# Will this change to a Trainium2 kernel pass its check?

The kernel runs 3 model parts in a row (swinl, fnetl, tinyllama) on the 8 cores of one Trainium2 chip. It is written with Tile and Bass and kept as a source tree under src/, which a build step joins into one file. The check builds it, runs it in the instruction-level simulator with the race detector on, and compares the outputs with a reference. The source before the change passes.

## The change

~~~diff
--- a/src/common/exchange.py
+++ b/src/common/exchange.py
@@ -29,4 +29,6 @@
         self._send(name, out, mine, None, rearrange="R (S p) n -> S (R p) n")
     def slices(self, name, mine):
         self._send(name, self.kn[name][:], mine, None, rearrange="R p S f -> S p R f")
+    def columns(self, name, mine):
+        self._send(name, self.kn[name][:], mine, None, repeat="R p j f -> S p j R f")
 
--- a/src/common/newton.py
+++ b/src/common/newton.py
@@ -11,4 +11,11 @@
         nc.vector.scalar_tensor_tensor(t, y, x, y, ALU.mult, ALU.mult)
         nc.vector.tensor_scalar(t, t, -0.5, 1.5, ALU.mult, ALU.add)
         nc.vector.tensor_tensor(y, y, t, ALU.mult)
+def wide(nc, y, x, t):
+    guess(nc, y, x)
+    for _ in range(3):
+        nc.vector.tensor_tensor(t, y, y, ALU.mult)
+        nc.vector.tensor_tensor(t, t, x, ALU.mult)
+        nc.vector.tensor_scalar(t, t, -0.5, 1.5, ALU.mult, ALU.add)
+        nc.vector.tensor_tensor(y, y, t, ALU.mult)
 
--- a/src/common/stream.py
+++ b/src/common/stream.py
@@ -6,13 +6,14 @@
         self.sems = [kn.tc.alloc_semaphore(f"stream{i}") for i in range(RING)]
         self.scratch = kn.nc.dram_tensor("stream_gate", [16, 2], mybir.dt.bfloat16)
         self.gates = 0
-    def issue(self, loads):
+    def issue(self, loads, queue=None):
+        queue = queue or self.kn.nc.sync
         for tile, parts, *more in loads:
             sem = self.sems[self.count % RING]
             self.count += 1
             with self.kn.tc.tile_critical(done={(sem, 16 * len(parts)): [tile[:], *more]}):
                 for out, src in parts:
-                    self.kn.nc.sync.dma_start(out=out, in_=src).then_inc(sem, 16)
+                    queue.dma_start(out=out, in_=src).then_inc(sem, 16)
     def gate(self, tile):
         self.kn.nc.sync.dma_start(out=self.scratch[self.gates : self.gates + 1, :], in_=tile[0:1, 0:2])
         self.gates += 1
--- a/src/common/vectors.py
+++ b/src/common/vectors.py
@@ -29,6 +29,6 @@
     evac.copy(nc, "v", cols[:, :n], ps[:])
     return views(kn, cols, names)
 def runs(kn, loaded, cols, names):
-    kn.nc.gpsimd.tensor_copy(cols[:], loaded[:])
+    kn.nc.vector.tensor_copy(cols[:], loaded[:])
     return views(kn, cols, names)
 
--- a/src/fnetl/norms.py
+++ b/src/fnetl/norms.py
@@ -1,6 +1,7 @@
+from src.common import newton
 from src.common.kinds import ACT, ALU, F32, P
 from src.common.norm import rsqrt
-from src.fnetl.config import CH, KT, LAST
+from src.fnetl.config import CH, EPS, KT, LAST
 WIDTH = {"last": CH, "rest": LAST}
 def center(kn, part, bank, square):
     nc, w, v = kn.nc, WIDTH[part], kn["v_" + part]
@@ -21,4 +22,20 @@
     r = kn.new("r_" + part)
     rsqrt(nc, r[:], ps[:], kn["eps6"][:])
     nc.vector.tensor_tensor(kn.new("n_" + part)[:], kn["c_" + part][:], r[:].unsqueeze(1).broadcast_to([P, KT, w]), ALU.mult)
+def scale_rest(kn, banks):
+    nc, part, r, diag = kn.nc, "rest", kn.new("r_rest"), kn.new("r_diag")
+    chunks = LAST // CH
+    ps = kn.psum("var_ps", [CH, chunks], F32, banks[0])
+    for c in range(chunks):
+        for k in range(KT):
+            nc.tensor.matmul(ps[:, c : c + 1], kn["sq_rest"][:, k, c * CH : (c + 1) * CH], kn["mean_w"][:, 0:1], start=k == 0, stop=k == KT - 1)
+    x, y, t = (r[:, i * chunks : (i + 1) * chunks] for i in range(3))
+    nc.vector.tensor_scalar(x, ps[:], EPS, None, ALU.add)
+    newton.wide(nc, y, x, t)
+    for c in range(chunks):
+        nc.vector.tensor_scalar(diag[:, c, :], kn["ident"][:CH, :CH], y[:, c : c + 1], None, ALU.mult)
+    wide = kn.psum("scale_ps", [P, LAST], F32, banks[1])
+    for c in range(chunks):
+        nc.tensor.matmul(wide[:, c * CH : (c + 1) * CH], kn["ones_f32"][:], diag[:, c, :], start=True, stop=True)
+    nc.vector.tensor_tensor(kn.new("n_" + part)[:], kn["c_" + part][:], wide[:].unsqueeze(1).broadcast_to([P, KT, LAST]), ALU.mult)
 
--- a/src/fnetl/out.py
+++ b/src/fnetl/out.py
@@ -3,10 +3,9 @@
     for j in range(4):
         src = kn["quad_rest"][32 * j : 32 * j + SH].rearrange("p c f -> p (c f)")
         kn.ex.gather(f"quad_all{j}", src)
-def y1_rest(kn):
+def y1_rest(kn, queues):
     for j in range(4):
         for c in range(3):
             dst = kn.outs[1][c * CH : (c + 1) * CH, j * QUAD : (j + 1) * QUAD].rearrange("(r p) f -> p r f", p=SH)
-            queue = kn.nc.sync if (j + c) % 2 == 0 else kn.nc.scalar
-            queue.dma_start(out=dst, in_=kn[f"quad_all{j}"][:, :, c * QUAD : (c + 1) * QUAD])
+            queues[(j + c) % len(queues)].dma_start(out=dst, in_=kn[f"quad_all{j}"][:, :, c * QUAD : (c + 1) * QUAD])
 
--- a/src/fnetl/plan.py
+++ b/src/fnetl/plan.py
@@ -14,9 +14,9 @@
     "f_bcol": ([P, KT], BF16, "f_dft", "f_dft"),
     "f_bias": ([P, FT], F32, "f_dft", "t_down"),
     "diag": ([P, KT, P], BF16, "f_dft", "t_down"),
-    "mean_w": ([P, P], BF16, "s_mlp", "t_mid"),
-    "sel": ([98, 32], BF16, "s_mlp", "end"),
-    "quad_mean": ([P, P], F32, "s_mlp", "end"),
+    "mean_w": ([P, P], BF16, "start", "t_up"),
+    "sel": ([98, 32], BF16, "start", "end"),
+    "quad_mean": ([P, P], F32, "start", "end"),
     "quad_g": ([P, 2, QUAD], BF16, "start", "end"),
     "g_last": ([P, 2, CH], BF16, "f_dft", "f_dft"),
     "xT_last": ([P, CH], BF16, "f_dft", "f_dft"),
@@ -33,9 +33,11 @@
     "sq_last": ([P, KT, CH], BF16, "f_norm", "f_norm"),
     "sq_rest": ([P, KT, LAST], BF16, "f_sum", "t_up"),
     "r_last": ([P, CH], F32, "f_norm", "f_norm"),
-    "r_rest": ([P, LAST], F32, "f_sum", "t_up"),
+    "r_rest": ([CH, 9], F32, "t_up", "t_up"),
+    "r_diag": ([CH, 3, CH], F32, "t_up", "t_up"),
+    "ones_f32": ([CH, P], F32, "start", "t_up"),
     "n_last": ([P, KT, CH], BF16, "f_norm", "f_mlp"),
-    "n_rest": ([P, KT, LAST], BF16, "f_sum", "t_down"),
+    "n_rest": ([P, KT, LAST], BF16, "t_up", "t_down"),
     "hid_last": ([P, FT, CH], BF16, "f_mlp", "f_mlp"),
     "hid_rest": ([P, FT, LAST], BF16, "t_mid", "t_down"),
     "quad_rest": ([P, 3, QUAD], BF16, "t_rest", "end"),
@@ -48,6 +50,6 @@
     PLAN[f"q_mv{_i}"] = ([P, 8], F32, "f_sum" if _last else "t_rest", "f_sum" if _last else "t_rest")
     PLAN[f"q_n{_i}"] = ([P, QUAD], F32, "f_sum" if _last else "t_rest", "f_sum" if _last else "t_rest")
     PLAN[f"quad_all{_i}"] = ([SH, CORES, 3 * QUAD], BF16, "t_rest", "end")
-PLAN["sel_wide"] = ([CH, CORES, SH], F32, "s_mlp", "s_mlp")
-PLAN["quad_wide"] = ([P, 7, P], F32, "s_mlp", "s_mlp")
+PLAN["sel_wide"] = ([CH, CORES, SH], F32, "start", "s_attn")
+PLAN["quad_wide"] = ([P, 7, P], F32, "start", "s_attn")
 
--- a/src/fnetl/prep.py
+++ b/src/fnetl/prep.py
@@ -4,6 +4,7 @@
 def constants(kn):
     nc = kn.nc
     nc.vector.memset(kn.new("mean_w")[:], 1.0 / D)
+    nc.vector.memset(kn.new("ones_f32")[:], 1.0)
     sel, wide = kn.new("sel"), kn.new("sel_wide")
     nc.vector.memset(sel[:], 0.0)
     nc.gpsimd.memset(wide[:], 1.0)
--- a/src/schedule.py
+++ b/src/schedule.py
@@ -15,9 +15,10 @@
 from src.tinyllama import plan as t_plan
 PHASES = (
     ["spread0", "spread1", "spread2", "late_all"],
-    ["early_all", "late_got0", "late_got1", "late_got2", "g_all_last", "v_last", "g_all_rest", *(f"early_got{r}" for r in range(4)), "got3", "zT", "v_rest"],
-    ["x_rows", "hid_all0", "hid_all1", "early_got4", "got0", "got1", "got2", "y2"],
-    ["y0_rows", *(f"quad_all{j}" for j in range(4))],
+    ["early_all", "late_got0", "late_got1", "late_got2", "g_all_last", "v_last", "g_all_rest"]
+    + ["early_got0", "early_got1", "got3", "v_rest", "early_got2", "zT", "early_got3", "early_got4"],
+    ["hid_all0", "hid_all1", "y0_rows", "x_rows", "got0", "got1", "y2", "got2"],
+    [f"quad_all{j}" for j in range(4)],
 )
 PLAN = {**consts.PLAN, **warm.PLAN, **s_plan.PLAN, **f_plan.PLAN, **t_plan.PLAN}
 def run(tc, ins, outs):
@@ -35,45 +36,49 @@
     warm.make(kn)
     warm.spin(kn, 10, 7)
     ex.open(PHASES[0])
-    s_load.late_small(kn)
     stream.issue(s_load.weights(kn, ("w_k", "w_q")))
     swinl.begin(kn)
-    warm.spin(kn, 8, 7)
-    stream.issue(s_load.bias(kn, 0))
+    warm.spin(kn, 6, 7)
     stream.issue(s_load.weights(kn, ("w_v",)))
     stream.issue(s_load.bias(kn, 1))
     stream.issue(s_load.bias(kn, 2))
     stream.issue(s_load.spread_tokens(kn))
     stream.issue(s_load.weights(kn, ("w_o", "w_up", "w_down")))
+    s_load.late_small(kn)
     spread.perm(kn)
     spread.slides(kn)
     spread.sel16(kn)
     f_load.small(kn)
     t_load.small(kn)
+    prep.constants(kn)
     stream.issue(f_load.weights(kn))
-    stream.issue(t_load.gate_up(kn))
-    stream.issue(t_load.down(kn))
+    gate_up_loads = t_load.gate_up(kn)
+    stream.issue(gate_up_loads[:4])
     swinl.attention(kn)
+    stream.gate(kn["late_all"][:, 0, :])
+    stream.issue(gate_up_loads[4:6])
+    ex.open(PHASES[1])
     proj.early(kn)
     tables.use(kn, tables.GELU)
-    ex.open(PHASES[1])
+    proj.send_early(kn)
     f_load.bias_rows(kn, (3,))
-    proj.send_early(kn)
-    prep.constants(kn)
-    warm.spin(kn, 16, 5)
+    prep.columns(kn)
+    t_load.columns(kn)
+    warm.spin(kn, 10, 5)
+    prep.fold(kn, 6)
+    dft.negate_sin(kn)
     swinl.late(kn)
-    swinl.early_up(kn, (0, 3))
-    swinl.late_sum(kn)
-    dft.negate_sin(kn)
+    fold.unit(kn, 0, 0, "gsgs")
+    swinl.late_sum(kn, [lambda: swinl.early_up(kn, (0, 3), (0,)), lambda: swinl.early_up(kn, (0, 3), (1,))])
     dft.tokens(kn, "last", (1, 2, 3))
+    fold.unit(kn, 1, 0, "gsgs")
+    swinl.early_up(kn, (0, 3), (2,))
     swinl.early_up(kn, (3, 5))
     tables.use(kn, tables.LN_EXP)
-    prep.columns(kn)
-    t_load.columns(kn)
-    fold.unit(kn, 0, 0, "gsgs")
     dft.features(kn, "last", 4)
-    prep.fold(kn, 5)
-    fold.unit(kn, 1, 0, "gsgs")
+    stream.gate(kn["v_last"][:, 0, :])
+    stream.issue(gate_up_loads[6:])
+    stream.issue(t_load.down(kn))
     dft.tokens(kn, "rest", (1, 2, 3), behind="v_last")
     norms.center(kn, "last", 0, "s")
     swinl.early_down(kn, 0, (6, 7))
@@ -86,48 +91,51 @@
     tables.use(kn, tables.LN_EXP)
     fold.unit(kn, 0, 1, "gsgs")
     dft.features(kn, "rest", 1)
-    swinl.early_down(kn, 2, (2, 3))
     ps = sums.total(kn, 3, 0)
     sums.norm(kn, 3, ps, 7, kn.new("z_own")[:], tables=True)
+    swinl.early_down(kn, 2, (2, 3))
     handover.send(kn, 7)
+    tables.use(kn, tables.SILU)
     fold.unit(kn, 1, 1, "gsgs")
     swinl.early_down(kn, 3, (5, 6))
+    swinl.early_down(kn, 4, (3, 4))
+    ex.open(PHASES[2])
     gate_up.begin(kn)
     gate_up.in_order(kn)
     norms.center(kn, "rest", 7, "v")
     ps0 = gate_up.matmuls(kn, 0)
     gate_up.mean_square(kn)
-    ex.open(PHASES[2])
-    norms.scale(kn, "rest", 5)
-    tables.use(kn, tables.SILU)
     gate_up.hidden(kn, 0, ps0)
-    s_sums.send_rows_late(kn)
     ps1 = gate_up.matmuls(kn, 1)
     gate_up.turn_and_send(kn, 0)
     gate_up.hidden(kn, 1, ps1)
     gate_up.turn_and_send(kn, 1)
     tables.use(kn, tables.GELU)
+    norms.scale_rest(kn, (0, 1))
+    s_sums.early(kn, (2, 3), "vs")
+    s_sums.send_rows_early(kn)
+    s_sums.send_rows_late(kn)
     f_load.bias_rows(kn, (0, 1, 2))
-    swinl.early_down(kn, 4, (0, 1))
-    f_mlp.up(kn, "rest", (2, 3))
-    for ch in range(3):
-        f_mlp.down(kn, "rest", ch, kn.new(f"part{ch}"), ((0, 1), (2, 3), (4, 5))[ch], "vs")
-        sums.send(kn, ch)
+    f_mlp.up(kn, "rest", (4, 5))
+    f_mlp.down(kn, "rest", 0, kn.new("part0"), (0, 1), "vs")
+    sums.send(kn, 0)
     y2 = down.begin(kn)
     down.half(kn, y2, 0)
+    f_mlp.down(kn, "rest", 1, kn.new("part1"), (2, 3), "vs")
+    sums.send(kn, 1)
     down.half(kn, y2, 1)
     down.finish(kn, y2)
+    f_mlp.down(kn, "rest", 2, kn.new("part2"), (4, 5), "vs")
+    sums.send(kn, 2)
+    s_sums.rows_early(kn, kn.nc.sync)
+    s_sums.rows_late(kn, kn.nc.scalar)
+    handover.y1_rows(kn, 0, "s")
     ex.open(PHASES[3])
     kn.new("quad_rest")
     for ch in range(3):
         ps = sums.total(kn, ch, 1 + ch)
         sums.norm(kn, ch, ps, 4, kn["quad_rest"][:, ch, :])
     out.send_rest(kn)
-    s_sums.early(kn, (5, 6), "vs")
-    s_sums.send_rows_early(kn)
-    handover.y1_rows(kn, 0, "s")
-    s_sums.rows_late(kn)
-    out.y1_rest(kn)
-    s_sums.rows_early(kn)
+    out.y1_rest(kn, (kn.nc.sync, kn.nc.scalar))
     ex.close()
 
--- a/src/swinl/layer.py
+++ b/src/swinl/layer.py
@@ -1,12 +1,13 @@
 from src.common import vectors, warm
 from src.common.kinds import F32, P
-from src.swinl import mlp, norms, order, proj, qkv, sums
+from src.swinl import load, mlp, norms, order, proj, qkv, sums
 from src.swinl.attention import Attention
 from src.swinl.config import BLOCKS, BLOCKS2, FT, LATE, RUNS, RUNS2
 def begin(kn):
     cols = vectors.runs(kn, kn["s_run"], kn.new("s_runs"), RUNS)
     norms.first_stats(kn)
     norms.first_turn(kn, cols)
+    kn.stream.issue(load.bias(kn, 0), kn.nc.scalar)
     kn.s_cols = vectors.blocks(kn, kn["s_rows"], kn.new("s_cols"), BLOCKS, 7)
     qkv.begin(kn)
 def attention(kn):
@@ -27,13 +28,15 @@
         out = kn.new(f"late_part{r}")
         mlp.down(kn, "late", r, out, ((5, 0), (1, 2), (3, 4))[r], "vs")
         mlp.send_late(kn, r, out)
-def late_sum(kn):
+def late_sum(kn, between):
     ps = kn.psum("x_ps", [P, LATE, P], F32, 5)
     kn.new("x")
     for r in range(LATE):
         sums.late(kn, r, ps, "v")
-def early_up(kn, tiles):
-    for m in range(FT):
+        if r < len(between):
+            between[r]()
+def early_up(kn, tiles, ms=range(FT)):
+    for m in ms:
         mlp.up(kn, "early", tiles, m, (6, 7, 0)[m])
 def early_down(kn, r, banks):
     out = kn.new(f"early_part{r}")
--- a/src/swinl/load.py
+++ b/src/swinl/load.py
@@ -16,13 +16,13 @@
     return [(x, [(x[r * SH : (r + 1) * SH, :], kn.ins["swinl_x"][bass.ds(kn.pid * SH + r * P, SH), :]) for r in range(CORES)])]
 def small(kn):
     q = kn.nc.scalar
-    vectors.load_runs(kn, q, kn.new("s_run"), RUNS)
     first = BIAS_ZERO - (P - 1) - kn.half * OWN
     table = kn.new("table")
     for a in range(3):
         for i in range(2):
             src = bass.AP(kn.ins["swinl_pos_bias"], first + (8 * a + 4 * i) * BIAS_ROW, [[BIAS_ROW, 4], [1, BIAS_SPAN]])
             q.dma_start(out=table[4 * a : 4 * a + 4, i, :], in_=src)
+    vectors.load_runs(kn, q, kn.new("s_run"), RUNS)
     vectors.load_blocks(kn, q, kn.new("s_rows"), BLOCKS)
 def late_small(kn):
     q = kn.nc.gpsimd
--- a/src/swinl/plan.py
+++ b/src/swinl/plan.py
@@ -13,20 +13,20 @@
     "pb1": ([P, UNITS // 3, WINDOW, 2], BF16, "start", "s_attn"),
     "pb2": ([P, UNITS // 3, WINDOW, 2], BF16, "start", "s_attn"),
     "w_up": ([P, KT, FF], BF16, "start", "f_mlp"),
-    "w_down": ([P, FT, D], BF16, "start", "t_mid"),
+    "w_down": ([P, FT, D], BF16, "start", "t_up"),
     "perm": ([P, P], BF16, "start", "s_proj"),
-    "perm_early": ([P, 96], BF16, "start", "t_rest"),
-    "slide": ([P, SLIDE], BF16, "start", "s_norm"),
+    "perm_early": ([P, 96], BF16, "start", "t_up"),
+    "slide": ([P, SLIDE], BF16, "start", "s_attn"),
     "own_slide": ([P, P], BF16, "start", "t_up"),
     "table": ([UNITS, 2, BIAS_SPAN], BF16, "start", "s_attn"),
     "pairs": ([UNITS, BIAS_SPAN, 2], BF16, "start", "s_attn"),
     "b_down": ([P, D], BF16, "start", "s_proj"),
-    "sel16": ([P, 2, 32], BF16, "start", "t_rest"),
-    "sel16_wide": ([P, CORES, SH], F32, "start", "s_norm"),
+    "sel16": ([P, 2, 32], BF16, "start", "t_up"),
+    "sel16_wide": ([P, CORES, SH], F32, "start", "s_attn"),
     "s_rows": ([12, P], BF16, "start", "s_attn"),
     "s_rows2": ([6, P], BF16, "start", "s_attn"),
     "s_run": ([P, 12], BF16, "start", "s_norm"),
-    "s_run2": ([P, 15], BF16, "start", "s_norm"),
+    "s_run2": ([P, 15], BF16, "start", "s_attn"),
     "s_cols": ([P, 12], F32, "start", "s_attn"),
     "s_cols2": ([P, 6], F32, "start", "s_attn"),
     "s_runs": ([P, 12], F32, "start", "s_norm"),
@@ -39,20 +39,20 @@
     "kT": ([P, KT, WINDOW], BF16, "s_attn", "s_attn"),
     "v": ([P, 2, HEADS, DIM + 1], BF16, "s_attn", "s_attn"),
     "mixT": ([P, KT, P], BF16, "s_attn", "s_proj"),
-    "x1b": ([P, D], BF16, "s_proj", "t_rest"),
+    "x1b": ([P, D], BF16, "s_proj", "t_up"),
     "h2": ([P, D], BF16, "s_proj", "s_proj"),
     "h2_late": ([P, KT, LATE * SH], BF16, "s_proj", "s_mlp"),
     "h2_early": ([P, KT, EARLY * SH], BF16, "s_proj", "f_dft"),
     "late_all": ([P, CORES, KT * LATE * SH], BF16, "start", "s_mlp"),
     "early_all": ([P, CORES, KT * EARLY * SH], BF16, "s_proj", "f_mlp"),
     "hid_late": ([P, FT, LATE * P], BF16, "s_mlp", "s_mlp"),
-    "hid_early": ([P, FT, EARLY * P], BF16, "s_mlp", "t_mid"),
+    "hid_early": ([P, FT, EARLY * P], BF16, "s_mlp", "t_up"),
     "x": ([P, LATE, P], BF16, "s_mlp", "end"),
     "bn": ([P, 3, 2, 6], F32, "s_norm", "s_proj"),
     "mv": ([P, 3, 4], F32, "s_norm", "s_proj"),
-    "x_rows": ([P, CORES, LATE * P], BF16, "t_up", "end"),
-    "y0_rows": ([EARLY * SH, CORES, D], BF16, "t_rest", "end"),
-    "y0_early": ([EARLY * SH, D], BF16, "t_rest", "end"),
+    "x_rows": ([P, LATE, CORES, P], BF16, "t_up", "end"),
+    "y0_rows": ([EARLY * SH, CORES, D], BF16, "t_up", "end"),
+    "y0_early": ([EARLY * SH, D], BF16, "t_up", "end"),
 }
 for _i in range(E_RING):
     PLAN[f"e{_i}"] = ([P, 2, WINDOW], BF16, "s_attn", "s_attn")
@@ -66,6 +66,6 @@
     PLAN[f"late_part{_i}"] = ([P, WIDE], BF16, "s_mlp", "f_dft")
     PLAN[f"late_got{_i}"] = ([P, CORES, P], BF16, "s_proj", "s_mlp")
 for _i in range(EARLY):
-    PLAN[f"early_part{_i}"] = ([P, D], BF16, "f_norm", "t_mid")
-    PLAN[f"early_got{_i}"] = ([P, D], BF16, "s_proj" if _i < 4 else "t_up", "t_rest")
+    PLAN[f"early_part{_i}"] = ([P, D], BF16, "s_mlp", "t_up")
+    PLAN[f"early_got{_i}"] = ([P, D], BF16, "s_proj", "t_up")
 
--- a/src/swinl/sums.py
+++ b/src/swinl/sums.py
@@ -17,15 +17,14 @@
         evac.copy(nc, engines[n], out[:, a:b], ps[: EARLY * SH, :])
 def send_rows_early(kn):
     kn.ex.gather("y0_rows", kn["y0_early"][:])
-def rows_early(kn):
+def rows_early(kn, queue):
     dst = kn.outs[0][: EARLY * P, :].rearrange("(r s i) f -> r i s f", r=EARLY, i=SH)
     for r in range(EARLY):
-        kn.nc.sync.dma_start(out=dst[r], in_=kn["y0_rows"][SH * r : SH * (r + 1)])
+        queue.dma_start(out=dst[r], in_=kn["y0_rows"][SH * r : SH * (r + 1)])
 def send_rows_late(kn):
-    kn.ex.gather("x_rows", kn["x"][:].rearrange("p r f -> p (r f)"))
-def rows_late(kn):
+    kn.ex.columns("x_rows", kn["x"][:])
+def rows_late(kn, queue):
     for r in range(LATE):
         first = (EARLY + r) * P
-        dst = kn.outs[0][first : first + P, :].rearrange("p (c f) -> p c f", f=P)
-        kn.nc.sync.dma_start(out=dst, in_=kn["x_rows"][:, : D // P, r * P : (r + 1) * P])
+        queue.dma_start(out=kn.outs[0][first : first + P, :], in_=kn["x_rows"][:, r, : D // P, :].rearrange("p c f -> p (c f)"))
 
~~~

## Review

The diff moves many PLAN lifetimes and reorders the calls in src/schedule.py, and its hunks begin at line 15. The question is which phase marks run between these calls, and in which order the exchanges open and send.

~~~text
$ cat -n src/schedule.py | sed -n '1,80p'
1	from contextlib import ExitStack
2	from src.common import consts, tables, warm
3	from src.common.context import Kernel
4	from src.fnetl import dft, norms, out, prep, sums
5	from src.fnetl import load as f_load
6	from src.fnetl import mlp as f_mlp
7	from src.fnetl import plan as f_plan
8	from src.swinl import layer as swinl
9	from src.swinl import proj, spread
10	from src.swinl import load as s_load
11	from src.swinl import plan as s_plan
12	from src.swinl import sums as s_sums
13	from src.tinyllama import down, fold, gate_up, handover
14	from src.tinyllama import load as t_load
15	from src.tinyllama import plan as t_plan
16	PHASES = (
17	    ["spread0", "spread1", "spread2", "late_all"],
18	    ["early_all", "late_got0", "late_got1", "late_got2", "g_all_last", "v_last", "g_all_rest", *(f"early_got{r}" for r in range(4)), "got3", "zT", "v_rest"],
19	    ["x_rows", "hid_all0", "hid_all1", "early_got4", "got0", "got1", "got2", "y2"],
20	    ["y0_rows", *(f"quad_all{j}" for j in range(4))],
21	)
22	PLAN = {**consts.PLAN, **warm.PLAN, **s_plan.PLAN, **f_plan.PLAN, **t_plan.PLAN}
23	def run(tc, ins, outs):
24	    with ExitStack() as stack:
25	        kn = Kernel(tc, ins, outs, stack, PLAN)
26	        stack.enter_context(tc.manual_schedule())
27	        stages(kn)
28	def stages(kn):
29	    stream, ex = kn.stream, kn.ex
30	    tables.use(kn, tables.LN_EXP)
31	    stream.issue(s_load.tokens(kn))
32	    s_load.small(kn)
33	    consts.make(kn)
34	    s_load.bias_table(kn)
35	    warm.make(kn)
36	    warm.spin(kn, 10, 7)
37	    ex.open(PHASES[0])
38	    s_load.late_small(kn)
39	    stream.issue(s_load.weights(kn, ("w_k", "w_q")))
40	    swinl.begin(kn)
41	    warm.spin(kn, 8, 7)
42	    stream.issue(s_load.bias(kn, 0))
43	    stream.issue(s_load.weights(kn, ("w_v",)))
44	    stream.issue(s_load.bias(kn, 1))
45	    stream.issue(s_load.bias(kn, 2))
46	    stream.issue(s_load.spread_tokens(kn))
47	    stream.issue(s_load.weights(kn, ("w_o", "w_up", "w_down")))
48	    spread.perm(kn)
49	    spread.slides(kn)
50	    spread.sel16(kn)
51	    f_load.small(kn)
52	    t_load.small(kn)
53	    stream.issue(f_load.weights(kn))
54	    stream.issue(t_load.gate_up(kn))
55	    stream.issue(t_load.down(kn))
56	    swinl.attention(kn)
57	    proj.early(kn)
58	    tables.use(kn, tables.GELU)
59	    ex.open(PHASES[1])
60	    f_load.bias_rows(kn, (3,))
61	    proj.send_early(kn)
62	    prep.constants(kn)
63	    warm.spin(kn, 16, 5)
64	    swinl.late(kn)
65	    swinl.early_up(kn, (0, 3))
66	    swinl.late_sum(kn)
67	    dft.negate_sin(kn)
68	    dft.tokens(kn, "last", (1, 2, 3))
69	    swinl.early_up(kn, (3, 5))
70	    tables.use(kn, tables.LN_EXP)
71	    prep.columns(kn)
72	    t_load.columns(kn)
73	    fold.unit(kn, 0, 0, "gsgs")
74	    dft.features(kn, "last", 4)
75	    prep.fold(kn, 5)
76	    fold.unit(kn, 1, 0, "gsgs")
77	    dft.tokens(kn, "rest", (1, 2, 3), behind="v_last")
78	    norms.center(kn, "last", 0, "s")
79	    swinl.early_down(kn, 0, (6, 7))
80	    norms.scale(kn, "last", 5)
~~~

Lines 1-80 of src/schedule.py show the order of the calls and of the exchange lists, but no phase marks: Kernel receives PLAN at line 25 and the stage names do not appear. The question, following from the PLAN entries in the diff, is where strings such as s_norm and t_up are turned into addresses, and where PLAN is used.

~~~text
$ grep -rnE '"s_norm"|"t_mid"|STAGES|Arena|arena|def (new|psum|open|close|place)|alloc_|add_dep|\.stages' src/common
src/common/stages.py:1:STAGES = (
src/common/stages.py:2:    "start", "s_norm", "s_attn", "s_proj", "s_mlp",
src/common/stages.py:3:    "f_dft", "f_norm", "f_mlp", "f_sum", "t_up", "t_mid", "t_down", "t_rest", "end",
src/common/stages.py:6:    return STAGES.index(stage)
src/common/arena.py:3:from src.common.stages import index
src/common/arena.py:12:def place(plan):
src/common/arena.py:29:class Arena:
src/common/arena.py:33:        self.sbuf = stack.enter_context(tc.tile_pool(name="arena", bufs=1))
src/common/arena.py:40:    def psum(self, name, shape, dtype, bank):
src/common/stream.py:6:        self.sems = [kn.tc.alloc_semaphore(f"stream{i}") for i in range(RING)]
src/common/exchange.py:7:    def open(self, names):
src/common/exchange.py:16:    def close(self):
src/common/context.py:1:from src.common.arena import Arena
src/common/context.py:7:        self.arena = Arena(tc, stack, plan)
src/common/context.py:11:    def new(self, name):
src/common/context.py:12:        self.t[name] = self.arena[name]
src/common/context.py:16:    def psum(self, name, shape, dtype, bank):
src/common/context.py:17:        return self.arena.psum(name, shape, dtype, bank)
~~~

The grep showed that stages are listed in src/common/stages.py and that src/common/arena.py:12 places PLAN and line 40 gives out PSUM banks. The question is how arena.py packs tiles whose stages do not overlap, whether all tiles are handed out from one tile or as separate tiles, and what happens when space runs out.

~~~text
$ cat -n src/common/arena.py | sed -n '1,60p'
1	import concourse.bass as bass
2	from concourse import mybir
3	from src.common.stages import index
4	SBUF_BYTES = 208 * 1024 - 512
5	BANK_BYTES = 2048
6	ALIGN = 64
7	def nbytes(shape, dtype):
8	    n = mybir.dt.size(dtype)
9	    for d in shape[1:]:
10	        n *= d
11	    return -(-n // ALIGN) * ALIGN
12	def place(plan):
13	    todo = sorted(plan, key=lambda n: (index(plan[n][2]), -nbytes(*plan[n][:2])))
14	    done, where, top = [], {}, 0
15	    for name in todo:
16	        shape, dtype, first, last = plan[name]
17	        size, a, b = nbytes(shape, dtype), index(first), index(last)
18	        taken = sorted((o, o + s) for o, s, x, y in done if x <= b and a <= y)
19	        at = 0
20	        for lo, hi in taken:
21	            if at + size <= lo:
22	                break
23	            at = max(at, hi)
24	        done.append((at, size, a, b))
25	        where[name] = at
26	        top = max(top, at + size)
27	    assert top <= SBUF_BYTES, f"the plan needs {top} bytes per partition, {SBUF_BYTES} are there"
28	    return where, top
29	class Arena:
30	    def __init__(self, tc, stack, plan):
31	        self.plan = plan
32	        self.where, self.top = place(plan)
33	        self.sbuf = stack.enter_context(tc.tile_pool(name="arena", bufs=1))
34	        self.banks = stack.enter_context(tc.tile_pool(name="banks", bufs=1, space=bass.MemoryType.PSUM))
35	        self.count = 0
36	    def __getitem__(self, name):
37	        shape, dtype, _, _ = self.plan[name]
38	        self.count += 1
39	        return self.sbuf.tile(shape, dtype, name=f"{name}_{self.count}", offset=self.where[name])
40	    def psum(self, name, shape, dtype, bank):
41	        assert 0 <= bank < 8
42	        self.count += 1
43	        return self.banks.tile(shape, dtype, name=f"{name}_{self.count}", offset=bank * BANK_BYTES)
~~~

Lines 12-28 of src/common/arena.py can give two tiles the same bytes when their stage ranges do not meet; stages are plan strings and line 39 allocates at a fixed offset. The diff calls prep.columns and prep.fold before swinl.late, while f_bias and diag stay at f_dft. The question is which tiles src/fnetl/prep.py creates and reads, and which bank it takes.

~~~text
$ cat -n src/fnetl/prep.py | sed -n '1,60p'
1	from src.common import vectors
2	from src.common.kinds import ALU, CORES, F32, P, X
3	from src.fnetl.config import BLOCKS, CH, D, FT, KT, RUNS, SH
4	def constants(kn):
5	    nc = kn.nc
6	    nc.vector.memset(kn.new("mean_w")[:], 1.0 / D)
7	    sel, wide = kn.new("sel"), kn.new("sel_wide")
8	    nc.vector.memset(sel[:], 0.0)
9	    nc.gpsimd.memset(wide[:], 1.0)
10	    nc.gpsimd.affine_select(wide[:], wide[:], [[-SH, CORES], [-1, SH]], ALU.is_equal, 0.0, base=0, channel_multiplier=1)
11	    with nc.allow_low_precision("0 or 1"):
12	        nc.vector.tensor_reduce(sel[:CH, :SH], wide[:].rearrange("p r t -> p t r"), X, ALU.add)
13	    nc.vector.memset(sel[96:98, :SH], 1.0)
14	    quad, q4 = kn.new("quad_mean"), kn.new("quad_wide")
15	    nc.gpsimd.memset(q4[:], 0.25)
16	    for d in range(7):
17	        nc.gpsimd.affine_select(q4[:, d, :], q4[:, d, :], [[-1, P]], ALU.is_equal, 0.0, base=32 * (d - 3), channel_multiplier=1)
18	    nc.vector.tensor_reduce(quad[:], q4[:].rearrange("p d j -> p j d"), X, ALU.add)
19	def columns(kn):
20	    nc = kn.nc
21	    kn.f_cols = vectors.blocks(kn, kn["f_rows"], kn.new("f_cols"), BLOCKS, 7)
22	    kn.f_runs = vectors.runs(kn, kn["f_run"], kn.new("f_runs"), RUNS)
23	    nc.vector.tensor_copy(kn.new("f_bcol")[:], kn.f_cols["fnetl_b_a0"])
24	    diag = kn.new("diag")
25	    for k in range(KT):
26	        nc.vector.tensor_scalar(diag[:, k, :], kn["ident"][:], kn.f_cols["fnetl_g_a0"][:, k : k + 1], 1.0 / CORES, ALU.mult, ALU.mult)
27	def fold(kn, bank):
28	    nc, up = kn.nc, kn["f_up"]
29	    ps = kn.psum("fold_ps", [P, FT], F32, bank)
30	    for m in range(FT):
31	        for k in range(KT):
32	            nc.tensor.matmul(ps[:, m : m + 1], up[:, k, m::FT], kn["f_bcol"][:, k : k + 1], start=k == 0, stop=k == KT - 1)
33	    nc.vector.tensor_tensor(kn.new("f_bias")[:], ps[:], kn.f_runs["fnetl_b_m0up"], ALU.add)
34	    for k in range(KT):
35	        nc.vector.tensor_scalar(up[:, k, :], up[:, k, :], kn.f_cols["fnetl_g_a0"][:, k : k + 1], None, ALU.mult)
~~~

prep.columns creates f_cols, f_runs, f_bcol and diag, and prep.fold creates f_bias and scales f_up in place; the diff runs both before swinl.late. constants creates sel_wide and quad_wide, which its PLAN hunk moves to start through s_attn. The question, from those names, is the exact size and stage range of each in src/fnetl/plan.py.

~~~text
$ cat -n src/fnetl/plan.py | sed -n '1,54p'
1	from src.common.kinds import BF16, CORES, F32, P
2	from src.fnetl.config import CH, D, FF, FT, KT, LAST, QUAD, SH, TOK, TT
3	PLAN = {
4	    "cd0": ([P, KT, P], BF16, "start", "f_sum"),
5	    "cd1": ([P, KT, P], BF16, "start", "f_sum"),
6	    "ct0": ([P, TT, TOK], BF16, "start", "f_norm"),
7	    "ct1": ([P, TT, TOK], BF16, "start", "f_norm"),
8	    "f_up": ([P, KT, FF], BF16, "start", "t_down"),
9	    "f_down": ([P, FT, D], BF16, "start", "t_down"),
10	    "f_run": ([P, FT], BF16, "start", "f_dft"),
11	    "f_runs": ([P, FT], F32, "f_dft", "f_norm"),
12	    "f_rows": ([16, P], BF16, "start", "f_dft"),
13	    "f_cols": ([P, 16], F32, "f_dft", "f_norm"),
14	    "f_bcol": ([P, KT], BF16, "f_dft", "f_dft"),
15	    "f_bias": ([P, FT], F32, "f_dft", "t_down"),
16	    "diag": ([P, KT, P], BF16, "f_dft", "t_down"),
17	    "mean_w": ([P, P], BF16, "s_mlp", "t_mid"),
18	    "sel": ([98, 32], BF16, "s_mlp", "end"),
19	    "quad_mean": ([P, P], F32, "s_mlp", "end"),
20	    "quad_g": ([P, 2, QUAD], BF16, "start", "end"),
21	    "g_last": ([P, 2, CH], BF16, "f_dft", "f_dft"),
22	    "xT_last": ([P, CH], BF16, "f_dft", "f_dft"),
23	    "g_all_last": ([P, CORES, 2 * CH], BF16, "s_proj", "f_dft"),
24	    "vT_last": ([P, CH], BF16, "f_dft", "f_norm"),
25	    "g_rest": ([P, 2, LAST], BF16, "f_norm", "f_mlp"),
26	    "xT_rest": ([P, LAST], BF16, "f_norm", "f_sum"),
27	    "g_all_rest": ([P, CORES, 2 * LAST], BF16, "s_proj", "f_sum"),
28	    "vT_rest": ([P, LAST], BF16, "f_sum", "t_up"),
29	    "v_last": ([P, KT, CH], BF16, "s_proj", "f_norm"),
30	    "v_rest": ([P, KT, LAST], BF16, "s_proj", "t_up"),
31	    "c_last": ([P, KT, CH], BF16, "f_norm", "f_norm"),
32	    "c_rest": ([P, KT, LAST], BF16, "f_sum", "t_up"),
33	    "sq_last": ([P, KT, CH], BF16, "f_norm", "f_norm"),
34	    "sq_rest": ([P, KT, LAST], BF16, "f_sum", "t_up"),
35	    "r_last": ([P, CH], F32, "f_norm", "f_norm"),
36	    "r_rest": ([P, LAST], F32, "f_sum", "t_up"),
37	    "n_last": ([P, KT, CH], BF16, "f_norm", "f_mlp"),
38	    "n_rest": ([P, KT, LAST], BF16, "f_sum", "t_down"),
39	    "hid_last": ([P, FT, CH], BF16, "f_mlp", "f_mlp"),
40	    "hid_rest": ([P, FT, LAST], BF16, "t_mid", "t_down"),
41	    "quad_rest": ([P, 3, QUAD], BF16, "t_rest", "end"),
42	}
43	for _i in range(4):
44	    _last = _i == 3
45	    PLAN[f"part{_i}"] = ([CH, D], BF16, "f_mlp" if _last else "t_down", "f_sum" if _last else "t_rest")
46	    PLAN[f"got{_i}"] = ([98, D], BF16, "s_proj" if _last else "t_up", "f_sum" if _last else "t_rest")
47	    PLAN[f"q_bn{_i}"] = ([P, 6], F32, "f_sum" if _last else "t_rest", "f_sum" if _last else "t_rest")
48	    PLAN[f"q_mv{_i}"] = ([P, 8], F32, "f_sum" if _last else "t_rest", "f_sum" if _last else "t_rest")
49	    PLAN[f"q_n{_i}"] = ([P, QUAD], F32, "f_sum" if _last else "t_rest", "f_sum" if _last else "t_rest")
50	    PLAN[f"quad_all{_i}"] = ([SH, CORES, 3 * QUAD], BF16, "t_rest", "end")
51	PLAN["sel_wide"] = ([CH, CORES, SH], F32, "s_mlp", "s_mlp")
52	PLAN["quad_wide"] = ([P, 7, P], F32, "s_mlp", "s_mlp")
~~~

In src/fnetl/plan.py, f_runs, f_cols, f_bcol, diag and f_bias begin at f_dft, so arena.py line 18 may place them on tiles that end at s_mlp. Open hazard: prep.columns and prep.fold now write these before swinl.late and late_sum. The question, from the diff's s_mlp entries, is which swinl tiles end at s_mlp and how large each swinl tile is.

~~~text
$ cat -n src/swinl/plan.py | sed -n '1,72p'
1	from src.common.kinds import BF16, CORES, F32, P
2	from src.swinl.config import BIAS_SPAN, D, DIM, EARLY, FF, FT, HEADS, KT, LATE, OWN, SH, SLIDE, UNITS, WIDE, WINDOW
3	E_RING, T_RING = 4, 3
4	PLAN = {
5	    "x_win0": ([P, D], BF16, "start", "s_norm"),
6	    "x_win1": ([P, D], BF16, "start", "s_norm"),
7	    "x_mine": ([P, D], BF16, "start", "s_proj"),
8	    "w_q": ([P, KT, D], BF16, "start", "s_attn"),
9	    "w_k": ([P, KT, D], BF16, "start", "s_attn"),
10	    "w_v": ([P, KT, D], BF16, "start", "s_attn"),
11	    "w_o": ([P, KT, D], BF16, "start", "s_proj"),
12	    "pb0": ([P, UNITS // 3, WINDOW, 2], BF16, "start", "s_attn"),
13	    "pb1": ([P, UNITS // 3, WINDOW, 2], BF16, "start", "s_attn"),
14	    "pb2": ([P, UNITS // 3, WINDOW, 2], BF16, "start", "s_attn"),
15	    "w_up": ([P, KT, FF], BF16, "start", "f_mlp"),
16	    "w_down": ([P, FT, D], BF16, "start", "t_mid"),
17	    "perm": ([P, P], BF16, "start", "s_proj"),
18	    "perm_early": ([P, 96], BF16, "start", "t_rest"),
19	    "slide": ([P, SLIDE], BF16, "start", "s_norm"),
20	    "own_slide": ([P, P], BF16, "start", "t_up"),
21	    "table": ([UNITS, 2, BIAS_SPAN], BF16, "start", "s_attn"),
22	    "pairs": ([UNITS, BIAS_SPAN, 2], BF16, "start", "s_attn"),
23	    "b_down": ([P, D], BF16, "start", "s_proj"),
24	    "sel16": ([P, 2, 32], BF16, "start", "t_rest"),
25	    "sel16_wide": ([P, CORES, SH], F32, "start", "s_norm"),
26	    "s_rows": ([12, P], BF16, "start", "s_attn"),
27	    "s_rows2": ([6, P], BF16, "start", "s_attn"),
28	    "s_run": ([P, 12], BF16, "start", "s_norm"),
29	    "s_run2": ([P, 15], BF16, "start", "s_norm"),
30	    "s_cols": ([P, 12], F32, "start", "s_attn"),
31	    "s_cols2": ([P, 6], F32, "start", "s_attn"),
32	    "s_runs": ([P, 12], F32, "start", "s_norm"),
33	    "s_runs2": ([P, 15], F32, "start", "f_mlp"),
34	    "s_flat": ([1, D], BF16, "start", "s_proj"),
35	    "h0": ([P, D], BF16, "s_norm", "s_norm"),
36	    "h1": ([P, D], BF16, "s_norm", "s_norm"),
37	    "hT": ([P, KT, WINDOW], BF16, "s_norm", "s_attn"),
38	    "qT": ([P, KT, OWN], BF16, "s_attn", "s_attn"),
39	    "kT": ([P, KT, WINDOW], BF16, "s_attn", "s_attn"),
40	    "v": ([P, 2, HEADS, DIM + 1], BF16, "s_attn", "s_attn"),
41	    "mixT": ([P, KT, P], BF16, "s_attn", "s_proj"),
42	    "x1b": ([P, D], BF16, "s_proj", "t_rest"),
43	    "h2": ([P, D], BF16, "s_proj", "s_proj"),
44	    "h2_late": ([P, KT, LATE * SH], BF16, "s_proj", "s_mlp"),
45	    "h2_early": ([P, KT, EARLY * SH], BF16, "s_proj", "f_dft"),
46	    "late_all": ([P, CORES, KT * LATE * SH], BF16, "start", "s_mlp"),
47	    "early_all": ([P, CORES, KT * EARLY * SH], BF16, "s_proj", "f_mlp"),
48	    "hid_late": ([P, FT, LATE * P], BF16, "s_mlp", "s_mlp"),
49	    "hid_early": ([P, FT, EARLY * P], BF16, "s_mlp", "t_mid"),
50	    "x": ([P, LATE, P], BF16, "s_mlp", "end"),
51	    "bn": ([P, 3, 2, 6], F32, "s_norm", "s_proj"),
52	    "mv": ([P, 3, 4], F32, "s_norm", "s_proj"),
53	    "x_rows": ([P, CORES, LATE * P], BF16, "t_up", "end"),
54	    "y0_rows": ([EARLY * SH, CORES, D], BF16, "t_rest", "end"),
55	    "y0_early": ([EARLY * SH, D], BF16, "t_rest", "end"),
56	}
57	for _i in range(E_RING):
58	    PLAN[f"e{_i}"] = ([P, 2, WINDOW], BF16, "s_attn", "s_attn")
59	    PLAN[f"top{_i}"] = ([P, 2], F32, "s_attn", "s_attn")
60	for _i in range(T_RING):
61	    PLAN[f"eT{_i}"] = ([P, 2, 2, P], BF16, "s_attn", "s_attn")
62	    PLAN[f"inv{_i}"] = ([P, 8], F32, "s_attn", "s_attn")
63	    PLAN[f"mix{_i}"] = ([P, 256], BF16, "s_attn", "s_proj")
64	    PLAN[f"spread{_i}"] = ([P, 256], BF16, "start", "s_proj")
65	for _i in range(LATE):
66	    PLAN[f"late_part{_i}"] = ([P, WIDE], BF16, "s_mlp", "f_dft")
67	    PLAN[f"late_got{_i}"] = ([P, CORES, P], BF16, "s_proj", "s_mlp")
68	for _i in range(EARLY):
69	    PLAN[f"early_part{_i}"] = ([P, D], BF16, "f_norm", "t_mid")
70	    PLAN[f"early_got{_i}"] = ([P, D], BF16, "s_proj" if _i < 4 else "t_up", "t_rest")
~~~

The entries of the plans are given in sizes, which arena.py lines 7-11 turn into bytes. The question is which numbers stand behind KT, FT, FF, LATE, EARLY, SH, LAST, CH, D and the others.

~~~text
$ grep -rnE '^[A-Z][A-Z0-9_]*(, [A-Z][A-Z0-9_]*)* = [^[{]*[0-9A-Z]+|^PLAN = \{.+' src
src/swinl/proj.py:5:BANKS, TURN_BANKS = (6, 7), (0, 1)
src/swinl/config.py:1:D = 768
src/swinl/config.py:2:KT = 6
src/swinl/config.py:3:HEADS = 24
src/swinl/config.py:4:DIM = 32
src/swinl/config.py:5:WINDOW = 256
src/swinl/config.py:6:UNITS = 12
src/swinl/config.py:7:OWN = 128
src/swinl/config.py:8:FF = 384
src/swinl/config.py:9:FT = 3
src/swinl/config.py:10:EPS = 1e-5
src/swinl/config.py:11:SCALE = 0.176776695
src/swinl/config.py:12:BIAS_ROW = 2047
src/swinl/config.py:13:BIAS_ZERO = 1023
src/swinl/config.py:14:BIAS_SPAN = 384
src/swinl/config.py:15:HALVES = ((0, 384), (384, 768))
src/swinl/config.py:16:SH = 16
src/swinl/config.py:17:LATE, EARLY = 3, 5
src/swinl/config.py:18:FIRST_LATE = 5
src/swinl/config.py:19:WIDE = 1024
src/swinl/config.py:25:SLIDE_AT, SLIDE = 112, 240
src/swinl/order.py:8:BANKS = (6, 7)
src/swinl/plan.py:3:E_RING, T_RING = 4, 3
src/swinl/attention.py:5:S_BANKS, T_BANKS, O_BANK = (0, 1, 2), (3, 4), 5
src/schedule.py:22:PLAN = {**consts.PLAN, **warm.PLAN, **s_plan.PLAN, **f_plan.PLAN, **t_plan.PLAN}
src/common/warm.py:2:PLAN = {"zeros": ([P, 512], BF16, "start", "end")}
src/common/arena.py:4:SBUF_BYTES = 208 * 1024 - 512
src/common/arena.py:5:BANK_BYTES = 2048
src/common/arena.py:6:ALIGN = 64
src/common/stream.py:2:RING = 8
src/common/kinds.py:2:BF16 = mybir.dt.bfloat16
src/common/kinds.py:3:F32 = mybir.dt.float32
src/common/kinds.py:4:ACT = mybir.ActivationFunctionType
src/common/kinds.py:5:ALU = mybir.AluOpType
src/common/kinds.py:6:X = mybir.AxisListType.X
src/common/kinds.py:7:P = 128
src/common/kinds.py:8:CORES = 8
src/common/order.py:2:SYNC = mybir.DependencyInfo(mybir.DependencyClass.Sync, mybir.DependencyReason.DATA)
src/common/newton.py:3:MAGIC = 0x5F3759DF
src/common/newton.py:4:I32 = mybir.dt.int32
(69 lines in all)
~~~

Lines 44-48 and 67 of src/swinl/plan.py show late_got0-2, h2_late, late_all and hid_late ending at s_mlp; the size grep gave swinl KT=6, SH=16, FT=3 but stopped before the fnetl and tinyllama numbers. The remaining plan that can fill the holes is t_plan of src/schedule.py line 22. The question is which tinyllama tiles start by f_dft and their shapes.

~~~text
$ cat -n src/tinyllama/plan.py | sed -n '1,70p'
1	from src.common.kinds import BF16, CORES, F32, P
2	from src.tinyllama.config import CHUNK, HALF, KT, OUT, SH, TOK, ZK
3	PLAN = {
4	    "t_rows": ([KT, P], BF16, "start", "f_dft"),
5	    "t_cols": ([P, KT], F32, "f_dft", "t_up"),
6	    "t_mean": ([P, 1], BF16, "start", "t_up"),
7	    "zT_own": ([P, ZK, SH], BF16, "f_sum", "f_sum"),
8	    "z_own": ([P, 256], BF16, "f_sum", "f_sum"),
9	    "zT": ([P, CORES, ZK * SH], BF16, "s_proj", "t_up"),
10	    "z": ([P, ZK, TOK], BF16, "t_up", "t_rest"),
11	    "z_sq": ([P, ZK, TOK], BF16, "t_up", "t_up"),
12	    "t_rms": ([TOK, 3], F32, "t_up", "t_up"),
13	    "t_silu": ([TOK, 2, HALF], F32, "t_up", "t_up"),
14	    "t_hid": ([TOK, 2, HALF], BF16, "t_up", "t_up"),
15	    "t_out": ([TOK, OUT], BF16, "t_down", "t_down"),
16	    "y2": ([TOK, CORES, OUT], BF16, "t_up", "end"),
17	    "y1_rows": ([TOK, ZK * P], BF16, "t_rest", "end"),
18	}
19	for _i in range(2):
20	    PLAN[f"t_hidT{_i}"] = ([P, 3, TOK], BF16, "start", "t_mid")
21	    PLAN[f"hid_all{_i}"] = ([P, CORES, 3 * TOK], BF16, "t_up", "t_down")
22	for _i in range(2):
23	    for _c in range(KT // CHUNK):
24	        PLAN[f"wg{_i}{_c}"] = ([P, CHUNK, 2 * HALF], BF16, "start", "t_up")
25	    PLAN[f"wd{_i}"] = ([P, CORES, 3, OUT], BF16, "start", "t_down")
~~~

src/tinyllama/plan.py showed t_cols as its one tile beginning at f_dft, and zT at s_proj; the weights wg and wd run from start. Placement by arena.py lines 12-28 needs figures. The question, from the config imports printed in both plans, is the value of the fnetl and tinyllama names and the shape of the constants ident and eps.

~~~text
$ grep -rnE '^(D|KT|FF|FT|TT|TOK|CH|LAST|QUAD|SH|CHUNK|HALF|OUT|ZK|T|TOKENS|ROWS|F)(, [A-Z_]+)* = |^    "(ident|eps)[a-z0-9_]*": |^PLAN\b|^    "[a-z0-9_]+": \(\[[^"]*"start", "end"\)' src
src/swinl/config.py:1:D = 768
src/swinl/config.py:2:KT = 6
src/swinl/config.py:8:FF = 384
src/swinl/config.py:9:FT = 3
src/swinl/config.py:16:SH = 16
src/swinl/plan.py:4:PLAN = {
src/schedule.py:22:PLAN = {**consts.PLAN, **warm.PLAN, **s_plan.PLAN, **f_plan.PLAN, **t_plan.PLAN}
src/common/warm.py:2:PLAN = {"zeros": ([P, 512], BF16, "start", "end")}
src/common/consts.py:2:PLAN = {
src/common/consts.py:3:    "ident": ([P, P], BF16, "start", "end"),
src/common/consts.py:5:    "one_row": ([1, P], BF16, "start", "end"),
src/common/consts.py:6:    "eps5": ([P, 1], F32, "start", "end"),
src/common/consts.py:7:    "eps6": ([P, 1], F32, "start", "end"),
src/tinyllama/config.py:1:D = 2048
src/tinyllama/config.py:2:KT = 16
src/tinyllama/config.py:3:CHUNK = 4
src/tinyllama/config.py:4:ZK = 8
src/tinyllama/config.py:5:TOK = 96
src/tinyllama/config.py:6:SH = 12
src/tinyllama/config.py:8:FF = 704
src/tinyllama/config.py:9:HALF = 352
src/tinyllama/config.py:11:OUT = 256
src/tinyllama/plan.py:3:PLAN = {
src/fnetl/config.py:1:D = 1024
src/fnetl/config.py:2:KT = 8
src/fnetl/config.py:3:TOK = 384
src/fnetl/config.py:4:TT = 3
src/fnetl/config.py:5:FT = 4
src/fnetl/config.py:6:FF = 512
src/fnetl/config.py:8:CH = 96
src/fnetl/config.py:9:SH = 12
src/fnetl/config.py:10:LAST = 288
src/fnetl/config.py:11:QUAD = 256
src/fnetl/plan.py:3:PLAN = {
src/fnetl/plan.py:20:    "quad_g": ([P, 2, QUAD], BF16, "start", "end"),
src/fnetl/plan.py:51:PLAN["sel_wide"] = ([CH, CORES, SH], F32, "s_mlp", "s_mlp")
src/fnetl/plan.py:52:PLAN["quad_wide"] = ([P, 7, P], F32, "s_mlp", "s_mlp")
~~~

With KT=8 the grep gives diag 8*128*2=2048 bytes; by arena.py lines 12-28 the s_proj tiles of 9216+7680+4608+3072 bytes fill w_q to w_v from 24576, so late_got0 lies at 49152-51200, exactly diag's first hole. The question, from sbuf.tile with offset in arena.py line 39, is how Tile treats overlapping tiles.

~~~text
$ grep -rnE '(def .*(release|overlap|tile_critical|manual_schedule|add_tile|tile)\(|[Oo]verlap.*(tile|offset|slot)|offset.*(overlap|releas)|released|deadlock)' docs
(library or docs, not printed)
~~~

The grep pointed to docs/trainium-docs/programming-models/02-tile.md, line 48 on hand-placed tiles and line 69 on reuse waits. It showed that tiles placed with offset= may overlap and that the first write of such a tile waits for the last use of those written before it on the same bytes. The question, at those lines, is what becomes of a reader of late_got0 that stands after diag's first write: a wait cycle, or a read of the new bytes.

~~~text
$ cat -n docs/trainium-docs/programming-models/02-tile.md | sed -n '38,98p'
(library or docs, not printed)
~~~

02-tile.md line 48 showed that the first write of a hand-placed tile waits for the last use of the tiles written before it on the same bytes. The remaining question is which lines read late_got and diag, and where exchange.py creates, signals and waits for its received tiles.

~~~text
$ grep -rnE 'late_got|"diag"|f_bias"|hid_late|hid_\{|"hid_"|def (late|open|_send|gather|close|slices)\b|kn\.new\(n|release|synchronizes|wait_ge|done=|remote_|kn\[f"\{?(part|late|name)|_got' src
src/swinl/sums.py:4:def late(kn, r, ps, eng):
src/swinl/sums.py:5:    nc, got = kn.nc, kn[f"late_got{r}"]
src/swinl/sums.py:16:            nc.tensor.matmul(ps[at : at + 32, :], kn["sel16"][:, r % 2, :], kn[f"early_got{r}"][:, a:b], start=False, stop=r % 2 == 1 or r == EARLY - 1)
src/swinl/layer.py:22:def late(kn):
src/swinl/layer.py:23:    kn.new("hid_late"), kn.new("hid_early")
src/swinl/mlp.py:11:    nc.scalar.activation(kn["hid_" + part][:, m, a * P : b * P], ps[:], ACT.Gelu_apprx_tanh, bias=kn.s_runs2["swinl_b_up"][:, m : m + 1])
src/swinl/mlp.py:18:            nc.tensor.matmul(ps[:], kn["hid_" + part][:, k, r * P : (r + 1) * P], kn["w_down"][:, k, a:b], start=k == 0, stop=not late and k == FT - 1)
src/swinl/mlp.py:25:    kn.ex.slices(f"late_got{r}", part[:].rearrange("p (s f) -> p s f", f=P))
src/swinl/mlp.py:27:    kn.ex.scatter_rows(f"early_got{r}", part[:])
src/swinl/plan.py:48:    "hid_late": ([P, FT, LATE * P], BF16, "s_mlp", "s_mlp"),
src/swinl/plan.py:67:    PLAN[f"late_got{_i}"] = ([P, CORES, P], BF16, "s_proj", "s_mlp")
src/swinl/plan.py:70:    PLAN[f"early_got{_i}"] = ([P, D], BF16, "s_proj" if _i < 4 else "t_up", "t_rest")
src/swinl/load.py:45:        t = kn.new(n)
src/schedule.py:18:    ["early_all", "late_got0", "late_got1", "late_got2", "g_all_last", "v_last", "g_all_rest", *(f"early_got{r}" for r in range(4)), "got3", "zT", "v_rest"],
src/schedule.py:19:    ["x_rows", "hid_all0", "hid_all1", "early_got4", "got0", "got1", "got2", "y2"],
src/common/stream.py:13:            with self.kn.tc.tile_critical(done={(sem, 16 * len(parts)): [tile[:], *more]}):
src/common/exchange.py:7:    def open(self, names):
src/common/exchange.py:11:        outs = [kn.new(n)[:] for n in names]
src/common/exchange.py:16:    def close(self):
src/common/exchange.py:20:    def _send(self, name, out, mine, behind, **pattern):
src/common/exchange.py:21:        inc = self.cc.remote_dma_broadcast_einops(out, mine, remote_sem=self.sems[name], **pattern)
src/common/exchange.py:25:    def gather(self, name, mine, behind=None):
src/common/exchange.py:30:    def slices(self, name, mine):
src/fnetl/sums.py:5:    kn.ex.scatter_rows(f"got{i}", kn[f"part{i}"][:], CH)
src/fnetl/mlp.py:6:    nc, w, hid = kn.nc, WIDTH[part], kn.new("hid_" + part)
src/fnetl/mlp.py:11:        nc.scalar.activation(hid[:, m, :], ps[:], ACT.Gelu_apprx_tanh, bias=kn["f_bias"][:, m : m + 1])
src/fnetl/mlp.py:17:            nc.tensor.matmul(ps[:], kn["hid_" + part][:, k, at], kn["f_down"][:, k, n * 512 : (n + 1) * 512], start=k == 0, stop=False)
src/fnetl/mlp.py:19:            nc.tensor.matmul(ps[:, k * P : (k + 1) * P], kn["n_" + part][:, 4 * n + k, at], kn["diag"][:, 4 * n + k, :], start=False, stop=k == 3)
src/fnetl/plan.py:15:    "f_bias": ([P, FT], F32, "f_dft", "t_down"),
src/fnetl/plan.py:16:    "diag": ([P, KT, P], BF16, "f_dft", "t_down"),
src/fnetl/prep.py:24:    diag = kn.new("diag")
src/fnetl/prep.py:33:    nc.vector.tensor_tensor(kn.new("f_bias")[:], ps[:], kn.f_runs["fnetl_b_m0up"], ALU.add)
~~~

The grep showed the readers: swinl/sums.py line 5 takes late_got and fnetl/mlp.py lines 11 and 19 read f_bias and diag. Of exchange.py it showed the creation of the tiles at line 11 and, at line 21, the send with a remote_sem for each name, but not the wait for an arrival. The open point for the run: do the early writes of diag and f_bias close a cycle of waits with late_got0 and hid_late?

## Verdict

1. The change runs prep.columns and prep.fold before swinl.late and late_sum, but diag, f_bias, f_cols, f_runs and f_bcol still begin at f_dft.
2. arena.py 12-28 reuses bytes ended at s_mlp. After wd (2*12288), s_proj fills 24576+9216+7680+4608+3072=49152. late_got0 lies at 49152-51200; diag, 8*128*2=2048 bytes, fits there.
3. h2_early ends at 51200+960=52160, hid_early at 52160+3840=56000, hid_late at 56000+2304=58304. g_last, xT_last and vT_last take 384+192+192 there, three 64-byte tiles follow, so f_bias lies at 56960, inside hid_late.
4. Before, swinl.late and late_sum preceded prep.columns, so hid_late and late_got0 had their last use first.
5. Now f_bias is written (prep.py 33) before hid_late (swinl/mlp.py 11, ScalarE). hid_late must wait for the last use of f_bias, fnetl/mlp.py 11, later on ScalarE: a cycle. diag and late_got0 share bytes too (fnetl/mlp.py 19, swinl/sums.py 5). 02-tile.md 48 describes the wait.
6. Open, not read: gate's scratch count, column and fold banks, x_rows' repeat pattern, the rest of consts.py, and exchange.py's release. They weigh less than the cycle. Likely outcome: deadlock at the build.

Forecast: deadlock.

## The check

~~~text
tile_stack_swinl_fnetl_tinyllama.py: 45 modules, 1334 lines
E   concourse.bass_interp.DeadlockException: Deadlock detected!
E   Tile diag_201_943 (needed by I-944, InstTensorScalarPtr from src/fnetl/prep.py:27) is waiting for a slot of tag 'offset=49152 bytes=2048 bufs=1 align_bytes=32' of pool 'arena' (bufs=1); all of that tag's slots are held by late_got0_182_898.
E   If the tiles on a line above must be live at the same time, raise bufs= for their tag or give some of them another tag.
E   If tiles on the same bytes must be live at the same time, give one of them other bytes, for example with offset= or a larger ring window.
Core 0 deadlocked waiting for tile slot diag_201_943 (space=SB, bytes=262144, tag=Some("offset=49152 bytes=2048 bufs=1 align_bytes=32_arena_95")) in I-944
(cores stuck: [0]; every core's waits and its program are in check.log)
1 failed
~~~

## Finding the cause

The run answered yes for diag and late_got0: the build stopped in a cycle of waits, diag_201_943 at prep.py line 27 wanting offset 49152 while late_got0_182_898 holds it. The question, from the calls the diff moved ahead of late_sum, is which other tiles fold.unit and the column helper of src/tinyllama create, and at which file lines.

~~~text
$ grep -rnE 'kn\.new\(|kn\.psum\(' src/tinyllama
src/tinyllama/down.py:7:    return kn.psum("y2_ps", [TOK, OUT], F32, BANK)
src/tinyllama/down.py:21:    nc, out = kn.nc, kn.new("t_out")
src/tinyllama/handover.py:5:    nc, ps = kn.nc, kn.psum("zT_ps", [P, 2, P], BF16, bank)
src/tinyllama/handover.py:8:    own = kn.new("zT_own")
src/tinyllama/handover.py:15:    nc, ps = kn.nc, kn.psum("y1_ps", [TOK, ZK, P], BF16, bank)
src/tinyllama/handover.py:18:    rows = kn.new("y1_rows")
src/tinyllama/load.py:5:    vectors.load_blocks(kn, kn.nc.gpsimd, kn.new("t_rows"), ["tinyllama_g_m"])
src/tinyllama/load.py:6:    kn.nc.vector.memset(kn.new("t_mean")[:], 2.0 / D)
src/tinyllama/load.py:8:        kn.nc.gpsimd.memset(kn.new(f"t_hidT{n}")[:], 0.0)
src/tinyllama/load.py:10:    kn.t_g = vectors.blocks(kn, kn["t_rows"], kn.new("t_cols"), ["tinyllama_g_m"], 7)["tinyllama_g_m"]
src/tinyllama/load.py:16:                t = kn.new(f"wg{i}{x}")
src/tinyllama/load.py:23:        t, full = kn.new(f"wd{n}"), HALF // 3
src/tinyllama/gate_up.py:7:    nc, z, zT = kn.nc, kn.new("z"), views(kn)
src/tinyllama/gate_up.py:11:    nc.scalar.activation(kn.new("z_sq")[:], z[:], ACT.Square)
src/tinyllama/gate_up.py:13:    nc, ps = kn.nc, kn.psum("ms_ps", [TOK, 1], F32, MS_BANK)
src/tinyllama/gate_up.py:16:    r = kn.new("t_rms")
src/tinyllama/gate_up.py:23:        ps = kn.psum("gu_ps", [TOK, HALF], F32, BANKS[n][i])
src/tinyllama/gate_up.py:33:    nc, ps = kn.nc, kn.psum("hidT_ps", [P, 3, TOK], BF16, TURN_BANKS[n])
src/tinyllama/gate_up.py:41:    kn.new("t_silu"), kn.new("t_hid")
~~~

For the fnetl side, following from the calls dft.negate_sin, dft.tokens and prep.columns in the diff: which lines of src/fnetl create a tile or take a bank, so that every f_dft or later tile that is now created before late_sum is known?

~~~text
$ grep -rnE 'kn\.new\(|kn\.psum\(|^def |cd1|cd_' src/fnetl
src/fnetl/sums.py:4:def send(kn, i):
src/fnetl/sums.py:6:def total(kn, i, bank):
src/fnetl/sums.py:7:    nc, ps = kn.nc, kn.psum("sum_ps", [P, QUAD], F32, bank)
src/fnetl/sums.py:11:def norm(kn, i, ps, bank, out, tables=False):
src/fnetl/sums.py:12:    nc, bn, mv, n = kn.nc, kn.new(f"q_bn{i}"), kn.new(f"q_mv{i}"), kn.new(f"q_n{i}")
src/fnetl/sums.py:16:    t = kn.psum("quad_ps", [P, 2], F32, bank)
src/fnetl/mlp.py:5:def up(kn, part, banks):
src/fnetl/mlp.py:6:    nc, w, hid = kn.nc, WIDTH[part], kn.new("hid_" + part)
src/fnetl/mlp.py:8:        ps = kn.psum("fup_ps", [P, w], F32, banks[m % len(banks)])
src/fnetl/mlp.py:12:def down(kn, part, ch, out, banks, engines):
src/fnetl/mlp.py:15:        ps = kn.psum("fdown_ps", [CH, 512], F32, banks[n])
src/fnetl/plan.py:5:    "cd1": ([P, KT, P], BF16, "start", "f_sum"),
src/fnetl/dft.py:5:def negate_sin(kn):
src/fnetl/dft.py:8:def tokens(kn, part, banks, behind=None):
src/fnetl/dft.py:10:    w, g, xT = hi - lo, kn.new("g_" + part), kn.new("xT_" + part)
src/fnetl/dft.py:11:    ps = kn.psum("xT_ps", [P, w], F32, banks[2])
src/fnetl/dft.py:16:        gp = kn.psum("g_ps", [P, w], F32, banks[s])
src/fnetl/dft.py:22:def features(kn, part, bank, behind=None):
src/fnetl/dft.py:25:    ps = kn.psum("y_ps", [P, w], F32, bank)
src/fnetl/dft.py:29:    v = kn.new("vT_" + part)
src/fnetl/load.py:4:def weights(kn):
src/fnetl/load.py:5:    names = (("cos_d", "cd0"), ("sin_d", "cd1"), ("cos_t", "ct0"), ("sin_t", "ct1"), ("w_m0up", "f_up"), ("w_m0down", "f_down"))
src/fnetl/load.py:8:        t = kn.new(tile)
src/fnetl/load.py:12:def small(kn):
src/fnetl/load.py:14:    vectors.load_blocks(kn, q, kn.new("f_rows"), BLOCKS)
src/fnetl/load.py:15:    vectors.load_runs(kn, q, kn.new("f_run"), RUNS)
src/fnetl/load.py:16:    quad = kn.new("quad_g")
src/fnetl/load.py:22:def bias_rows(kn, chunks):
src/fnetl/out.py:2:def send_rest(kn):
src/fnetl/out.py:6:def y1_rest(kn, queues):
src/fnetl/norms.py:6:def center(kn, part, bank, square):
src/fnetl/norms.py:8:    ps = kn.psum("mean_ps", [P, w], F32, bank)
src/fnetl/norms.py:11:    c, sq = kn.new("c_" + part), kn.new("sq_" + part)
src/fnetl/norms.py:17:def scale(kn, part, bank):
src/fnetl/norms.py:19:    ps = kn.psum("var_ps", [P, w], F32, bank)
src/fnetl/norms.py:22:    r = kn.new("r_" + part)
src/fnetl/norms.py:24:    nc.vector.tensor_tensor(kn.new("n_" + part)[:], kn["c_" + part][:], r[:].unsqueeze(1).broadcast_to([P, KT, w]), ALU.mult)
src/fnetl/norms.py:25:def scale_rest(kn, banks):
src/fnetl/norms.py:26:    nc, part, r, diag = kn.nc, "rest", kn.new("r_rest"), kn.new("r_diag")
src/fnetl/norms.py:28:    ps = kn.psum("var_ps", [CH, chunks], F32, banks[0])
(55 lines in all)
~~~

Tiles that start at s_mlp may take bytes of tiles that end at s_proj, by arena.py line 18. Before diag and its companions are put there, the question is at which lines the s_proj-ended tiles x_mine, w_o, perm, b_down, s_flat, h2, mixT and spread are read, and whether swinl.late is among them.

~~~text
$ grep -rnE 'kn\["(x_mine|w_o|perm|b_down|s_flat|h2|mixT|bn|mv)"\]|new\("(h2|mixT|bn|mv)"\)|spread\{|kn\[f"(mix|spread)|ones_row|"b_down"|s_flat' src
src/swinl/proj.py:10:        nc.tensor.matmul(ps[:], kn["one_row"][:], kn["s_flat"][:, a:b], start=True, stop=False)
src/swinl/proj.py:11:        nc.tensor.matmul(ps[:], kn["perm"][:], kn["x_mine"][:, a:b], start=False, stop=False)
src/swinl/proj.py:13:            nc.tensor.matmul(ps[:], kn["mixT"][:, k, :], kn["w_o"][:, k, a:b], start=False, stop=False)
src/swinl/proj.py:15:    nc, mv = kn.nc, kn["mv"][:, 2]
src/swinl/proj.py:18:            nc.tensor.matmul(ps[:], kn["mixT"][:, k, :], kn["w_o"][:, k, a:b], start=False, stop=k == KT - 1)
src/swinl/proj.py:19:        norm.part_stats(nc, kn["bn"][:, 2], n, ps[:])
src/swinl/proj.py:20:    norm.finish_stats(nc, kn["bn"][:, 2], mv, kn["eps5"][:])
src/swinl/proj.py:21:    h2 = kn.new("h2")
src/swinl/proj.py:31:        turn_runs(nc, kn.h2_ps[i], kn["h2"], kn["ident"], range(3 * i, 3 * i + 3), KT)
src/swinl/proj.py:48:        nc.vector.tensor_tensor(x1b[:, a:b], ps[:], kn["b_down"][:, a:b], ALU.add)
src/swinl/plan.py:23:    "b_down": ([P, D], BF16, "start", "s_proj"),
src/swinl/plan.py:34:    "s_flat": ([1, D], BF16, "start", "s_proj"),
src/swinl/plan.py:64:    PLAN[f"spread{_i}"] = ([P, 256], BF16, "start", "s_proj")
src/swinl/attention.py:11:        kn.new("mixT")
src/swinl/attention.py:48:        kn.ex.scatter_rows(f"spread{rnd}", mix[:])
src/swinl/attention.py:53:            nc.tensor.matmul(ps[:, i, :], kn[f"spread{rnd}"][:, i * P : (i + 1) * P], kn["perm"][:], start=True, stop=True)
src/swinl/attention.py:56:            evac.add(nc, engines[i], kn["mixT"][:, k, :], ps[:, i, :], kn.s_cols2["swinl_b_v"][:, k : k + 1])
src/swinl/load.py:31:    q.dma_start(out=kn.new("s_flat")[:], in_=kn.ins["swinl_b_o"][:].unsqueeze(0))
src/swinl/load.py:32:    q.dma_start(out=kn.new("b_down")[:], in_=kn.ins["swinl_b_down"][:].partition_broadcast(P))
src/swinl/norms.py:7:        norm.part_stats(kn.nc, kn["bn"][:, i], c, x[:, a:b])
src/swinl/norms.py:9:    norm.finish_stats(kn.nc, kn["bn"][:, i], kn["mv"][:, i], kn["eps5"][:])
src/swinl/norms.py:10:    norm.apply(kn.nc, h, x, kn["mv"][:, i])
src/swinl/norms.py:21:    kn.new("bn"), kn.new("mv"), kn.new("hT")
~~~

The grep showed these s_proj-ended tiles read in src/swinl/proj.py and attention.py, b_down at proj.py line 48. The earlier listings showed the f_dft tiles created by columns and fold in prep.py, at load.py line 10 and at dft.py lines 10 and 29. The question is in which function line 48 stands, and what send_early still reads after early.

~~~text
$ cat -n src/swinl/proj.py | sed -n '14,60p'
14	def finish(kn):
15	    nc, mv = kn.nc, kn["mv"][:, 2]
16	    for n, (ps, (a, b)) in enumerate(zip(kn.o_ps, HALVES)):
17	        for k in (4, 5):
18	            nc.tensor.matmul(ps[:], kn["mixT"][:, k, :], kn["w_o"][:, k, a:b], start=False, stop=k == KT - 1)
19	        norm.part_stats(nc, kn["bn"][:, 2], n, ps[:])
20	    norm.finish_stats(nc, kn["bn"][:, 2], mv, kn["eps5"][:])
21	    h2 = kn.new("h2")
22	    nc.vector.scalar_tensor_tensor(mv[:, 3:4], mv[:, 0:1], -1.0, mv[:, 2:3], ALU.mult, ALU.mult)
23	    (a, b), (c, d) = HALVES
24	    norm.apply(nc, h2[:, c:d], kn.o_ps[1][:], mv)
25	    nc.scalar.activation(h2[:, a:b], kn.o_ps[0][:], ACT.Identity, bias=mv[:, 3:4], scale=mv[:, 2:3])
26	def turn(kn):
27	    nc, g, b = kn.nc, kn.s_runs2["swinl_g_m"], kn.s_runs2["swinl_b_m"]
28	    late, early = kn.new("h2_late"), kn.new("h2_early")
29	    kn.h2_ps = [kn.psum("h2_ps", [P, 3, P], BF16, bank) for bank in TURN_BANKS]
30	    for i in range(2):
31	        turn_runs(nc, kn.h2_ps[i], kn["h2"], kn["ident"], range(3 * i, 3 * i + 3), KT)
32	    for j in range(3):
33	        for i, eng in enumerate("vs"):
34	            k = 3 * i + j
35	            src = kn.h2_ps[i][:, j, :96].rearrange("p (r t) -> p r t", t=32)[:, :, :SH]
36	            evac.affine(nc, eng, late[:, k, :].rearrange("p (r t) -> p r t", t=SH), src, g[:, k : k + 1], b[:, k : k + 1])
37	    kn.ex.gather("late_all", late[:].rearrange("p k t -> p (k t)"))
38	def early(kn):
39	    nc, g, b, out = kn.nc, kn.s_runs2["swinl_g_m"], kn.s_runs2["swinl_b_m"], kn["h2_early"]
40	    for j in range(3):
41	        for i, eng in enumerate("vs"):
42	            k = 3 * i + j
43	            src = kn.h2_ps[i][:, j, :96].rearrange("p (r t) -> p r t", t=32)[:, :, SH:]
44	            evac.affine(nc, eng, out[:, k, : LATE * SH].rearrange("p (r t) -> p r t", t=SH), src, g[:, k : k + 1], b[:, k : k + 1])
45	            evac.affine(nc, eng, out[:, k, LATE * SH :], kn.h2_ps[i][:, j, 96:], g[:, k : k + 1], b[:, k : k + 1])
46	    x1b = kn.new("x1b")
47	    for ps, (a, b) in zip(kn.o_ps, HALVES):
48	        nc.vector.tensor_tensor(x1b[:, a:b], ps[:], kn["b_down"][:, a:b], ALU.add)
49	def send_early(kn):
50	    kn.ex.gather("early_all", kn["h2_early"][:].rearrange("p k t -> p (k t)"), behind="late_all")
~~~

Following layer.py lines 22-23, where the grep showed late creating hid_late and hid_early: the question is whether swinl.late calls the function that holds proj.py line 48, which would put a read of b_down behind prep.columns and prep.fold.

~~~text
$ cat -n src/swinl/layer.py | sed -n '1,50p'
1	from src.common import vectors, warm
2	from src.common.kinds import F32, P
3	from src.swinl import load, mlp, norms, order, proj, qkv, sums
4	from src.swinl.attention import Attention
5	from src.swinl.config import BLOCKS, BLOCKS2, FT, LATE, RUNS, RUNS2
6	def begin(kn):
7	    cols = vectors.runs(kn, kn["s_run"], kn.new("s_runs"), RUNS)
8	    norms.first_stats(kn)
9	    norms.first_turn(kn, cols)
10	    kn.stream.issue(load.bias(kn, 0), kn.nc.scalar)
11	    kn.s_cols = vectors.blocks(kn, kn["s_rows"], kn.new("s_cols"), BLOCKS, 7)
12	    qkv.begin(kn)
13	def attention(kn):
14	    kn.s_cols2 = vectors.blocks(kn, kn["s_rows2"], kn.new("s_cols2"), BLOCKS2, 7)
15	    kn.s_runs2 = vectors.runs(kn, kn["s_run2"], kn.new("s_runs2"), RUNS2)
16	    at = Attention(kn)
17	    order.run(kn, at, kn.s_cols)
18	    proj.begin(kn)
19	    warm.spin(kn, 4, 3)
20	    at.mix_turn(2, 2, "vs")
21	    proj.finish(kn)
22	    proj.turn(kn)
23	def late(kn):
24	    kn.new("hid_late"), kn.new("hid_early")
25	    for m in range(FT):
26	        mlp.up(kn, "late", (0, LATE), m, 2 + m)
27	    for r in range(LATE):
28	        out = kn.new(f"late_part{r}")
29	        mlp.down(kn, "late", r, out, ((5, 0), (1, 2), (3, 4))[r], "vs")
30	        mlp.send_late(kn, r, out)
31	def late_sum(kn, between):
32	    ps = kn.psum("x_ps", [P, LATE, P], F32, 5)
33	    kn.new("x")
34	    for r in range(LATE):
35	        sums.late(kn, r, ps, "v")
36	        if r < len(between):
37	            between[r]()
38	def early_up(kn, tiles, ms=range(FT)):
39	    for m in ms:
40	        mlp.up(kn, "early", tiles, m, (6, 7, 0)[m])
41	def early_down(kn, r, banks):
42	    out = kn.new(f"early_part{r}")
43	    mlp.down(kn, "early", r, out, banks, "vs")
44	    mlp.send_early(kn, r, out)
~~~

fold.unit stands before late_sum in the diff and created no tile in the tinyllama grep, nor did it show its engines. The question, in src/tinyllama/fold.py, is which tiles fold.unit reads and writes in place, and whether it needs t_cols from load.py line 10.

~~~text
$ cat -n src/tinyllama/fold.py | sed -n '1,30p'
1	from src.common.kinds import ACT, ALU
2	from src.tinyllama.config import CHUNK, ZK
3	HALFWAY = ZK // CHUNK
4	def scale_second(kn, i, c, engines):
5	    second = kn[f"wg{i}{c + HALFWAY}"]
6	    for k in range(CHUNK):
7	        at, g = second[:, k, :], kn.t_g[:, ZK + c * CHUNK + k : ZK + c * CHUNK + k + 1]
8	        if engines[k] == "s":
9	            kn.nc.scalar.activation(at, at, ACT.Copy, scale=g)
10	        else:
11	            kn.nc.gpsimd.tensor_scalar(at, at, g, None, ALU.mult)
12	def add(kn, i, c):
13	    first, second = kn[f"wg{i}{c}"], kn[f"wg{i}{c + HALFWAY}"]
14	    for k in range(CHUNK):
15	        at, g = first[:, k, :], kn.t_g[:, c * CHUNK + k : c * CHUNK + k + 1]
16	        kn.nc.vector.scalar_tensor_tensor(at, at, g, second[:, k, :], ALU.mult, ALU.add)
17	def unit(kn, i, c, engines):
18	    scale_second(kn, i, c, engines)
19	    add(kn, i, c)
~~~

fold.py showed unit scaling the wg tiles in place with kn.t_g, which load.py line 10 takes from t_cols, and proj.py line 48 reads b_down in early, ahead of columns in the changed schedule; layer.py's late reads no s_proj-ended tile that the grep listed. The question for this run is whether an s_mlp start clears the cycle of waits.

The build stops because diag (prep.py line 27) waits for bytes 49152-51200, held by late_got0. The change runs prep.columns, t_load.columns and prep.fold before swinl.late and late_sum, yet the plans still start diag, f_bias, f_cols, f_runs, f_bcol and t_cols at f_dft. arena.py line 18 therefore gives them bytes of tiles that end at s_mlp: late_got0 ends at 49152+2048, and diag needs 8*128*2=2048. late_got0 is created by the earlier ex.open(PHASES[1]), filled in swinl.late and taken at swinl/sums.py line 5, after diag's write; diag waits for a last use that stands behind it. By the same arithmetic f_bias likely shares bytes with hid_late. The moved calls in schedule.py set it off.

~~~diff
--- a/src/fnetl/plan.py
+++ b/src/fnetl/plan.py
@@ -8,12 +8,12 @@
     "f_up": ([P, KT, FF], BF16, "start", "t_down"),
     "f_down": ([P, FT, D], BF16, "start", "t_down"),
     "f_run": ([P, FT], BF16, "start", "f_dft"),
-    "f_runs": ([P, FT], F32, "f_dft", "f_norm"),
+    "f_runs": ([P, FT], F32, "s_mlp", "f_norm"),
     "f_rows": ([16, P], BF16, "start", "f_dft"),
-    "f_cols": ([P, 16], F32, "f_dft", "f_norm"),
-    "f_bcol": ([P, KT], BF16, "f_dft", "f_dft"),
-    "f_bias": ([P, FT], F32, "f_dft", "t_down"),
-    "diag": ([P, KT, P], BF16, "f_dft", "t_down"),
+    "f_cols": ([P, 16], F32, "s_mlp", "f_norm"),
+    "f_bcol": ([P, KT], BF16, "s_mlp", "f_dft"),
+    "f_bias": ([P, FT], F32, "s_mlp", "t_down"),
+    "diag": ([P, KT, P], BF16, "s_mlp", "t_down"),
     "mean_w": ([P, P], BF16, "start", "t_up"),
     "sel": ([98, 32], BF16, "start", "end"),
     "quad_mean": ([P, P], F32, "start", "end"),
--- a/src/tinyllama/plan.py
+++ b/src/tinyllama/plan.py
@@ -2,7 +2,7 @@
 from src.tinyllama.config import CHUNK, HALF, KT, OUT, SH, TOK, ZK
 PLAN = {
     "t_rows": ([KT, P], BF16, "start", "f_dft"),
-    "t_cols": ([P, KT], F32, "f_dft", "t_up"),
+    "t_cols": ([P, KT], F32, "s_mlp", "t_up"),
     "t_mean": ([P, 1], BF16, "start", "t_up"),
     "zT_own": ([P, ZK, SH], BF16, "f_sum", "f_sum"),
     "z_own": ([P, 256], BF16, "f_sum", "f_sum"),
~~~

The build likely gets past diag, f_bias and the column tiles, because from s_mlp on they share no bytes with late_got, hid_late or late_all. The plan likely still fits in SBUF. The kernel likely passes; the points left open in the review, such as the x_rows pattern, remain untested until this run.

~~~text
tile_stack_swinl_fnetl_tinyllama.py: 45 modules, 1334 lines
Relative error of output 0 in the simulator: 4.618e-03
Relative error of output 1 in the simulator: 6.329e-03
Relative error of output 2 in the simulator: 7.771e-03
1 passed
~~~

The fix was run again with one part left out at a time (lines of the changed kernel):
- src/fnetl/plan.py:11: needed; without it: E   concourse.bass_interp.DeadlockException: Deadlock detected!
- src/fnetl/plan.py:13: needed; without it: E   concourse.bass_interp.DeadlockException: Deadlock detected!
- src/tinyllama/plan.py:5: needed; without it: E   concourse.bass_interp.DeadlockException: Deadlock detected!

## Why

The change moved prep.columns, t_load.columns and prep.fold ahead of swinl.late in src/schedule.py but left diag, f_bias, f_cols, f_runs, f_bcol and t_cols starting at f_dft. Line 18 of src/common/arena.py lets such tiles share bytes with tiles ending at s_mlp. The build stopped in a deadlock: diag, written at prep.py line 27, waited for the slot at offset 49152 held by late_got0, which src/swinl/sums.py line 5 takes later, in late_sum. Starting the six tiles at s_mlp passed; leaving out the part at fnetl/plan.py:11, fnetl/plan.py:13 (four tiles) or tinyllama/plan.py:5 brought a deadlock back. No run isolates f_bias against hid_late. For these six tiles, an f_dft start held with the three calls behind late_sum and failed with them ahead of swinl.late, where an s_mlp start held.

Read before the verdict: src/schedule.py:1-80, src/common/arena.py:1-60, src/fnetl/prep.py:1-60, src/fnetl/plan.py:1-54, src/swinl/plan.py:1-72, src/tinyllama/plan.py:1-70, docs/trainium-docs/programming-models/02-tile.md:38-98.
